# Will this change to a Trainium2 kernel pass its check?

The kernel runs 3 model parts in a row (fnetl, yuan, dsdec) on the 8 cores of one Trainium2 chip. It is written with Tile and Bass and kept as a source tree under src/, which a build step joins into one file. The check builds it, runs it in the instruction-level simulator with the race detector on, and compares the outputs with a reference. The source before the change passes.

## The change

~~~diff
--- a/src/fnetl/stage_norm.py
+++ b/src/fnetl/stage_norm.py
@@ -1,14 +1,12 @@
 from concourse import mybir
 from src.common import fold, norm
 from src.common.constants import vec
-from src.common.layout import zero_tail
 from src.fnetl.config import KD, ROWS
 from src.yuan import enter
 ADD, MULT = mybir.AluOpType.add, mybir.AluOpType.mult
 def run(kit):
     nc, a, pe, act, dve = kit.nc, kit.arena, kit.pe, kit.act, kit.dve
     with kit.section("fnetl_norm") as s:
-        kit.pool.tick(zero_tail(nc.gpsimd, a["WDN"]))
         residual = [a["X1R"][:, 4 * h : 4 * h + 4, :].rearrange("p m t -> p (m t)") for h in range(2)]
         for part in range(2):
             fold.start(kit, part, residual[part])
@@ -37,7 +35,6 @@
         act.tick(nc.scalar.copy(a["Y0R"][:ROWS, :], rows))
         s.ends(act, a["Y0R"])
         s.last()
-        s.ends(kit.pool, a["WDN"])
         s.ends(pe, *a.get("CB", "IDF", "X1R", "VB", "SQ", "SQ2", "ONES_B", "Y0T"))
         s.ends(act, *a.get("VB", "VS", "CV", "SQ", "LNR", "Y0T", "EPS", "SQ2"))
         s.ends(dve, *a.get("VB", "VS", "CV", "LNR", "Y0T", "VECB"))
--- a/src/schedule.py
+++ b/src/schedule.py
@@ -41,6 +41,7 @@
 def yuan(kit):
     a, send = kit.arena, kit.exchange.send
     send(gather(flat(a["ZN"]), a["GZ"][:]), to_root(a["Y0R"][:80, :], a["Y0G"][:], lambda r: a["Y0G"][:, r, :]))
+    prepare.zero_short_block(kit)
     prepare.turn_angles(kit, 0)
     stage_attention.run(kit)
     store(kit, kit.outs[0][:, :].rearrange("(r p) f -> p r f", r=8), a["Y0G"][:])
--- a/src/yuan/prepare.py
+++ b/src/yuan/prepare.py
@@ -1,5 +1,6 @@
 from concourse import mybir
 from src.common.constants import vec
+from src.common.layout import zero_tail
 from src.yuan.config import KZ
 ALU = mybir.AluOpType
 RING = 4
@@ -19,6 +20,11 @@
             kit.act.hold(nc.vector, kit.act.tick(nc.scalar.mul(high, w[:, k + KZ, :], scale)))
             gain = vec(kit, "yuan_g_a")[:, k : k + 1]
             self.added.append(kit.dve.tick(nc.vector.scalar_tensor_tensor(w[:, k, :], w[:, k, :], gain, high, ALU.mult, ALU.add)))
+def zero_short_block(kit):
+    with kit.section("yuan_zero") as s:
+        kit.pool.tick(zero_tail(kit.nc.gpsimd, kit.arena["WDN"]))
+        s.last()
+        s.ends(kit.pool, kit.arena["WDN"])
 def turn_angles(kit, bank):
     nc, a, pe, dve = kit.nc, kit.arena, kit.pe, kit.dve
     with kit.section("yuan_angles") as s:
~~~

## Review

The change moves the zero_tail write on WDN from the fnetl_norm section to a new yuan_zero section after the two sends. Which lines of src/ name WDN or zero_tail, so that its placement, writers and readers can be listed?

~~~text
$ grep -rnE 'WDN|zero_tail' src
src/common/plan.py:75:    "WDN": ("C", 0, (128, 6, 2048), bf),
src/common/layout.py:9:def zero_tail(engine, t):
src/fnetl/stage_norm.py:4:from src.common.layout import zero_tail
src/fnetl/stage_norm.py:11:        kit.pool.tick(zero_tail(nc.gpsimd, a["WDN"]))
src/fnetl/stage_norm.py:40:        s.ends(kit.pool, a["WDN"])
src/dsdec/stage_ffn.py:2:from src.common.layout import cols, zero_tail
src/dsdec/stage_ffn.py:12:        dve.tick(zero_tail(nc.vector, a["HID3"]))
src/dsdec/stage_ffn.py:49:                    w = a["WDN"][:, k, cols(KD // 2 * part + m)]
src/dsdec/stage_ffn.py:57:        s.ends(pe, *a.get("X3T", "GO", "CB", "SQ3", "ONES_B", "WG3", "WU3", "HID3", "WDN"))
src/dsdec/loads.py:28:    wd, src = a["WDN"], ins["dsdec_w_down"]
src/yuan/stage_ffn.py:3:from src.common.layout import cols, zero_tail
src/yuan/stage_ffn.py:12:        pool.tick(zero_tail(nc.gpsimd, a["HID"]))
src/yuan/stage_ffn.py:54:                    nc.tensor.matmul(out, a["WDN"][:, k, cols(m)], a["HID"][:, k, :], start=k == 0, stop=False)
src/yuan/stage_ffn.py:58:                nc.tensor.matmul(out, a["WDN"][half, len(FT) - 1, cols(m)], a["HID"][half, len(FT) - 1, :], start=False, stop=False)
src/yuan/stage_ffn.py:70:        kit.stream.hold(nc.tensor, "WDN")
src/yuan/stage_ffn.py:74:        s.ends(pe, *a.get("HID", "WDN", "XM", "CB"))
src/yuan/loads.py:22:    wd, src = kit.arena["WDN"], kit.ins["yuan_w_down"]
src/yuan/loads.py:23:    out += [Load("WDN", wd, wd[:, k, :], src[128 * k : 128 * k + 128, :]) for k in range(5)]
src/yuan/loads.py:24:    return out + [Load("WDN", wd, wd[at : at + HID - 640, 5, :], src[640:HID, :]) for at in (0, 64)]
~~~

WDN sits at line 75 of src/common/plan.py in region C at offset 0, is loaded in src/yuan/loads.py lines 22 to 24, named in src/dsdec/loads.py line 28, and read by the stage_ffn files of yuan and dsdec. Which other tensors share region C bytes with WDN?

~~~text
$ cat -n src/common/plan.py | sed -n '1,80p'
1	from concourse import mybir
2	bf, f32 = mybir.dt.bfloat16, mybir.dt.float32
3	REGIONS = {
4	    "K": 7552,
5	    "A": 44032,
6	    "B": 32768,
7	    "C": 24576,
8	    "D": 16384,
9	    "F": 27648,
10	    "H": 12288,
11	    "OUT": 10240,
12	    "IN": 10240,
13	    "W1": 2560,
14	    "W2": 6144,
15	    "W6": 4864,
16	    "W7": 1280,
17	    "W8": 1280,
18	    "W9": 1664,
19	    "W11": 4096,
20	    "W12": 768,
21	    "W13": 2304,
22	}
23	PLACES = {
24	    "CB": ("K", 0, (128, 640), bf),
25	    "ONES_B": ("K", 1280, (128, 128), bf),
26	    "IDF": ("K", 1536, (128, 128), f32),
27	    "VECB": ("K", 2048, (128, 108), bf),
28	    "YGA": ("K", 2272, (128, 16), f32),
29	    "EPS": ("K", 2336, (128, 1), f32),
30	    "TURN3": ("K", 2368, (128, 2), bf),
31	    "COS2": ("K", 2400, (128, 320), bf),
32	    "SIN2": ("K", 3040, (128, 320), bf),
33	    "M3": ("K", 3680, (128, 128), bf),
34	    "M3S": ("K", 3936, (128, 64), bf),
35	    "STAT": ("K", 4064, (128, 64), f32),
36	    "LNR": ("K", 4320, (128, 160), f32),
37	    "GCR": ("K", 4960, (3, 512), bf),
38	    "QP": ("K", 5984, (128, 5, 3, 32), bf),
39	    "MASK": ("K", 7488, (128, 1), f32),
40	    "ZERO": ("K", 6976, (128, 256), bf),
41	    "X": ("A", 0, (128, 5, 1024), bf),
42	    "CD": ("A", 10240, (128, 8, 1024), bf),
43	    "SD": ("A", 26624, (128, 8, 1024), bf),
44	    "CT": ("C", 0, (128, 2, 640), bf),
45	    "X1R": ("C", 0, (128, 8, 80), f32),
46	    "CTT": ("C", 2560, (128, 5, 160), bf),
47	    "PT": ("C", 4160, (128, 8, 2, 80), bf),
48	    "XO": ("C", 6720, (128, 1024), bf),
49	    "TABF": ("C", 8768, (128, 512), f32),
50	    "VECR": ("C", 10816, (128, 128), bf),
51	    "CSN": ("C", 11584, (128, 2, 3, 128), bf),
52	    "Y0R": ("C", 13120, (128, 1024), bf),
53	    "H1": ("C", 15360, (128, 4, 640), bf),
54	    "WU1": ("D", 0, (128, 8, 512), bf),
55	    "WD1": ("D", 8192, (128, 4, 1024), bf),
56	    "FOLD": ("H", 0, (128, 4, 256), bf),
57	    "VS": ("W1", 0, (128, 8, 80), f32),
58	    "CV": ("W2", 0, (128, 8, 80), f32),
59	    "SQ": ("W2", 2560, (128, 8, 80), bf),
60	    "X1B0": ("W2", 3840, (128, 4, 80), bf),
61	    "X1B1": ("W2", 4480, (128, 4, 80), bf),
62	    "VB": ("W7", 0, (128, 8, 80), bf),
63	    "Y0T": ("W8", 0, (128, 8, 80), bf),
64	    "Y0G": ("F", 0, (80, 8, 1024), bf),
65	    "OUT0": ("OUT", 0, (128, 8, 320), bf),
66	    "OUT1": ("OUT", 5120, (128, 8, 320), bf),
67	    "IN0": ("IN", 0, (128, 8, 320), bf),
68	    "IN1": ("IN", 5120, (128, 8, 320), bf),
69	    "WG": ("A", 0, (128, 16, 688), bf),
70	    "WU": ("A", 22016, (128, 16, 688), bf),
71	    "WQ": ("B", 0, (128, 16, 256), bf),
72	    "WK": ("B", 8192, (128, 16, 256), bf),
73	    "WV": ("B", 16384, (128, 16, 256), bf),
74	    "WO": ("B", 24576, (128, 2, 2048), bf),
75	    "WDN": ("C", 0, (128, 6, 2048), bf),
76	    "ZN": ("W12", 0, (128, 8, 40), bf),
77	    "GZ": ("IN", 0, (128, 8, 320), bf),
78	    "GZC": ("IN", 5120, (128, 8, 320), bf),
79	    "PTT": ("D", 0, (128, 2, 3, 320), bf),
80	    "V": ("D", 3840, (128, 3, 256), bf),
~~~

Lines 44 to 53 of plan.py put ten other tensors, X1R and Y0R among them, in region C with WDN, which spans 6 * 2048 * 2 = 24576 bytes from 0; H1 ends at 15360 + 4 * 640 * 2 = 20480. What partitions and blocks does zero_tail write, and does it return one instruction that a tick can count?

~~~text
$ cat -n src/common/layout.py | sed -n '1,40p'
1	from src.common.stream import Load
2	def cols(block):
3	    return slice(128 * block, 128 * block + 128)
4	def load(kit, place, name, pieces=1):
5	    a, src = kit.arena[place], kit.ins[name]
6	    blocks = src.shape[0] // 128
7	    whole, step = src[:, :].rearrange("(k p) f -> p k f", k=blocks), blocks // pieces
8	    return [Load(place, a, a[:, i : i + step, :], whole[:, i : i + step, :]) for i in range(0, blocks, step)]
9	def zero_tail(engine, t):
10	    last = t.shape[1] - 1
11	    engine.memset(t[32:64, last, :], 0.0)
12	    return engine.memset(t[64:128, last, :], 0.0)
~~~

layout.py lines 9 to 12 zero partitions 32 to 127 of block 5 and return the second memset. loads.py line 24 loads part of those rows, so hazard one is a load issued before the zeroing. What does a Section reset at entry and list at its end?

~~~text
$ cat -n src/common/section.py | sed -n '1,80p'
1	class Section:
2	    def __init__(self, kit, name):
3	        self.kit, self.done = kit, {}
4	        self.guard = kit.tc.tile_critical(name=name, done=self.done)
5	    def __enter__(self):
6	        for line in self.kit.lines:
7	            line.n = 0
8	        self.kit.arena.touched.clear()
9	        self.kit.arena.used.clear()
10	        self.kit.stream.enter(self)
11	        self.guard.__enter__()
12	        return self
13	    def ends(self, line, *tensors):
14	        self.at(line.sem, line.n, tensors)
15	    def ends_all(self, *lines):
16	        for line in lines:
17	            self.ends(line, *(self.kit.arena.banks[i] for i in sorted(self.kit.arena.touched)))
18	    def at(self, sem, value, tensors):
19	        self.done.setdefault((sem, value), []).extend(t[:] for t in tensors)
20	    def last(self):
21	        for line in self.kit.lines:
22	            if line.n:
23	                line.chain()
24	                line.tick(line.engine.nop())
25	                self.at(line.sem, line.n, ())
26	    def __exit__(self, *exc):
27	        listed = {t.name for tensors in self.done.values() for t in tensors}
28	        missing = {name for name in self.kit.arena.used if self.kit.arena.placed[name].name not in listed}
29	        assert exc[0] or not missing, f"done= leaves out {sorted(missing)}: the section would drain"
30	        for line in self.kit.lines:
31	            assert exc[0] or not line.n or (line.sem, line.n) in self.done, "last() is missing"
32	        return self.guard.__exit__(*exc)
~~~

section.py resets each line count at entry. In what order does yuan/loads.py list the loads, and what stands ahead of the WDN entries?

~~~text
$ cat -n src/yuan/loads.py | sed -n '1,40p'
1	from src.common import layout
2	from src.common.stream import Load
3	from src.yuan.config import HID
4	def angles(kit):
5	    out, csn = [], kit.arena["CSN"]
6	    for c, name in enumerate(("yuan_cos", "yuan_sin")):
7	        src = kit.ins[name]
8	        for half in (slice(0, 64), slice(64, 128)):
9	            out.append(Load("CSN", csn, csn[:120, c, 0:2, half], src[0:240, :].rearrange("(i p) e -> p i e", i=2)))
10	            out.append(Load("CSN", csn, csn[:80, c, 2, half], src[240:320, :]))
11	    return out
12	def plan(kit):
13	    out = []
14	    for place, name in (("WK", "yuan_w_k"), ("WQ", "yuan_w_q"), ("WV", "yuan_w_v")):
15	        out += layout.load(kit, place, name)
16	    out += angles(kit)
17	    wo, src = kit.arena["WO"], kit.ins["yuan_w_o"]
18	    out += [Load("WO", wo, wo[:, h, :], src[128 * h : 128 * h + 128, :]) for h in range(2)]
19	    gate, up = layout.load(kit, "WG", "yuan_w_gate", 4), layout.load(kit, "WU", "yuan_w_up", 4)
20	    for pair in zip(gate, up):
21	        out += pair
22	    wd, src = kit.arena["WDN"], kit.ins["yuan_w_down"]
23	    out += [Load("WDN", wd, wd[:, k, :], src[128 * k : 128 * k + 128, :]) for k in range(5)]
24	    return out + [Load("WDN", wd, wd[at : at + HID - 640, 5, :], src[640:HID, :]) for at in (0, 64)]
~~~

yuan/loads.py lines 12 to 24 put the WDN loads after WG and WU, and CSN, at bytes 11584 to 13120 of region C, before WO. What does exchange.send wait on?

~~~text
$ cat -n src/common/exchange.py | sed -n '1,80p'
1	from typing import NamedTuple
2	from concourse import mybir
3	from concourse.libnrt import PhysicalAddress, get_dma_mask_from_physical, logical_to_physical_core_id
4	CORES = [list(range(8))]
5	ARMS = 128
6	class Part(NamedTuple):
7	    src: object
8	    dst: object
9	    form: dict
10	    slot: object = None
11	def gather(src, dst):
12	    return Part(src, dst, dict(repeat="R p f -> S p R f"))
13	def scatter(src, dst):
14	    return Part(src, dst, dict(rearrange="R p S f -> S p R f"))
15	def to_root(src, dst, slot):
16	    return Part(src, dst, {}, slot)
17	class Exchange:
18	    def __init__(self, tc):
19	        self.tc = tc
20	    def send(self, *parts):
21	        outs = [part.dst for part in parts]
22	        with self.tc.collective(replica_groups=CORES, shared_outs=outs, sems=len(outs)) as cc:
23	            waits = []
24	            for part, arrived in zip(parts, cc.sems):
25	                if part.slot:
26	                    self._to_root(cc, arrived, part)
27	                else:
28	                    waits.append((part, arrived, cc.remote_dma_broadcast_einops(part.dst, part.src, remote_sem=arrived, **part.form)))
29	            for part, arrived, step in waits:
30	                cc.wait_inc(arrived, step, acquire=[part.dst])
31	        self.tc.no_sync_barrier()
32	    def _to_root(self, cc, arrived, part):
33	        for arm in self.tc.SwitchCoreId([mybir.EngineType.Pool], n=ARMS):
34	            rank, root = place_of(arm)
35	            engines = get_dma_mask_from_physical(int(arm), root.phys)
36	            cc.remote_dma(part.slot(rank), part.src, remote_sem=arrived, pid=root.pnc, routing_id=root.rid, dma_engine_mask=engines)
37	            if rank == 0:
38	                cc.wait_inc(arrived, sum(masks_to_root(arm)), acquire=[part.dst])
39	    def on_root(self, engines):
40	        for arm in self.tc.SwitchCoreId(engines, n=ARMS):
41	            if place_of(arm)[0] == 0:
42	                yield arm
43	def place_of(arm):
44	    rank = arm.logical % 8
45	    return rank, PhysicalAddress.from_phys(logical_to_physical_core_id(arm.logical - rank, arm.node_id_4))
46	def masks_to_root(arm):
47	    cores = [logical_to_physical_core_id(arm.logical + r, arm.node_id_4) for r in range(8)]
48	    return [get_dma_mask_from_physical(core, int(arm)).bit_count() for core in cores]
~~~

Hazards to settle: bytes shared with a live tensor of region C, the WDN load losing its wait, and the restart of the pool line's count. Where does the library define tile_critical, collective and no_sync_barrier?

~~~text
$ grep -rnE 'def (tile_critical|collective|no_sync_barrier|SwitchCoreId|remote_dma|wait_inc)\b' lib/concourse
(library or docs, not printed)
~~~

At which lines do the documentation pages speak of tile_critical, no_sync_barrier and done=?

~~~text
$ grep -rnE 'tile_critical|no_sync_barrier|done=' docs
(library or docs, not printed)
~~~

Block 5 at 20480 meets none of the tensors of plan.py lines 44 to 53. docs/trainium-docs/programming-models/02-tile.md has tile_critical at lines 118 to 180. What waits does a section with done= take at entry?

~~~text
$ cat -n docs/trainium-docs/programming-models/02-tile.md | sed -n '116,182p'
(library or docs, not printed)
~~~

For a section with done=, 02-tile.md lines 151 to 157 say that Tile holds an instruction of the body until what came before on its own tensors is done, that tensors which alloc_sbuf_tensor_at put on shared bytes under different names are aliases, whose accesses are ordered like overlapping ones to a single tensor at the edges of a body and in code that is in none, and that the count of a listed semaphore at entry is added to the body's own wait_ge calls. Which sections, feeds and ends does stage_attention.py open after turn_angles?

~~~text
$ cat -n src/yuan/stage_attention.py | sed -n '1,40p'
1	from src.common import evacuate
2	from src.common.layout import cols
3	from src.yuan import attend
4	from src.yuan.config import KD, ROWS
5	def run(kit):
6	    nc, a, pe, act, dve = kit.nc, kit.arena, kit.pe, kit.act, kit.dve
7	    with kit.section("yuan_attention") as s:
8	        kit.warm(s, 7, 5)
9	        mixed = attend.run(kit, s)
10	        kit.stream.feed(until="WU", after=(pe, 2))
11	        act.hold(nc.tensor, mixed)
12	        def product(blocks, outs):
13	            ends = []
14	            for m, out in zip(blocks, outs):
15	                for h in range(2):
16	                    ins = nc.tensor.matmul(out, a["WO"][:, h, cols(m)], a["MIX"][:, h, :], start=h == 0, stop=h == 1)
17	                ends.append(ins)
18	            return ends
19	        evacuate.by_receiver(kit, s, KD, (4, 7, 0, 1, 5, 6), product, per_part=8, tokens=ROWS)
20	        s.last()
21	        s.ends(kit.pool, *a.get("GZ", "GZC"))
22	        s.ends(pe, *a.get("AB", "QK", "V", "P", "PTT", "MIX", "WO", "CB"))
23	        s.ends(act, *a.get("QK", "V", "P", "PTT", "MIX", "STAT"))
24	        s.ends(dve, *a.get("AB", "COS2", "SIN2", "V", "P", "PTT", "STAT"))
25	        s.ends_all(pe, act, dve)
~~~

The feed at stage_attention.py line 10 stops at WU. Which tile.py lines describe release of a send's source?

~~~text
$ grep -rnE 'class TileCollectiveContext|releases? ``in_ap``|local_sem=|source .*(release|overwrit)|in_ap.*(release|free)' lib/concourse/tile.py
(library or docs, not printed)
~~~

The class TileCollectiveContext starts at line 603 of lib/concourse/tile.py. Does the end of a to_root send of Y0R hold a later alias write?

~~~text
$ cat -n lib/concourse/tile.py | sed -n '603,681p'
(library or docs, not printed)
~~~

tile.py lines 632 to 636 give a send without local_sem a Tile completion semaphore. Still open: the scheduler code itself was not read. Does the changed kernel pass the check?

## Verdict

1. The change moves the zeroing of WDN block 5 from fnetl_norm to a new section behind the send of Y0R in schedule.py.
2. Bytes: plan.py puts block 5 of WDN at 20480 to 24576 of region C; H1 ends at 20480, and CSN and Y0R lie below it. The memset touches no byte of CSN.
3. Zero before load: the memset covers rows that yuan/loads.py line 24 loads. The feed in yuan_attention stops at WU (stage_attention.py line 10), and yuan/loads.py lists WDN after WU, so the WDN loads start after it, and 02-tile.md lines 153 to 154 make them wait for the listed WDN value. Before, fnetl_norm gave that value; now yuan_zero does.
4. Y0R: WDN shares its bytes. Before, the first writes of WDN behind the send were the later loads. Now the memset comes ahead of them and likely waits for the send, on the completion semaphore Tile assigns (exchange.py passes no local_sem). The loads stay behind it.
5. Counts: section.py restarts the count of the pool line per section, and for a semaphore listed in done= Tile raises the values of the wait_ge calls in the body by what it has counted on that semaphore before the section; last() makes the nop value 2, and WDN is listed there.
6. The heaviest risk is step 4; the scheduler's handling was not read, so it stays partly open, but the documented alias rule covers it. Expected: a pass, with angles likely later.

Forecast: passes.

## The check

~~~text
tile_stack_fnetl_yuan_dsdec.py: 41 modules, 1780 lines
Relative error of output 0 in the simulator: 2.731e-03
Relative error of output 1 in the simulator: 6.265e-03
Relative error of output 2 in the simulator: 7.225e-03
1 passed
~~~

## What the pass rests on

The check passed with relative errors 2.731e-03, 6.265e-03 and 7.225e-03, so the answer holds. The order chosen is that yuan_zero comes before the WDN loads, since its memset covers rows that yuan/loads.py line 24 fills. With those loads started in yuan_attention and the section moved behind it, do outputs 1 and 2 leave the tolerance?

The zeroing must come before the WDN loads of yuan/loads.py line 24, because zero_tail clears partitions 32 to 127 of block 5, while yuan/loads.py line 24 fills 48 rows from 0 and 48 from 64, with HID taken as 688, the last dimension of WG and WU in plan.py. The patch starts the WDN loads in yuan_attention and puts yuan_zero behind it. Tile still orders the memset behind the load as a write of the same tensor, so no race should arise, but 16 weight rows of the lower copy and all 48 of the upper copy become zero.

~~~diff
--- a/src/schedule.py
+++ b/src/schedule.py
@@ -41,9 +41,9 @@
 def yuan(kit):
     a, send = kit.arena, kit.exchange.send
     send(gather(flat(a["ZN"]), a["GZ"][:]), to_root(a["Y0R"][:80, :], a["Y0G"][:], lambda r: a["Y0G"][:, r, :]))
-    prepare.zero_short_block(kit)
     prepare.turn_angles(kit, 0)
     stage_attention.run(kit)
+    prepare.zero_short_block(kit)
     store(kit, kit.outs[0][:, :].rearrange("(r p) f -> p r f", r=8), a["Y0G"][:])
     scatter_parts(kit)
     yuan_norm.run(kit)
--- a/src/yuan/stage_attention.py
+++ b/src/yuan/stage_attention.py
@@ -7,7 +7,7 @@
     with kit.section("yuan_attention") as s:
         kit.warm(s, 7, 5)
         mixed = attend.run(kit, s)
-        kit.stream.feed(until="WU", after=(pe, 2))
+        kit.stream.feed(until="WDN", after=(pe, 2))
         act.hold(nc.tensor, mixed)
         def product(blocks, outs):
             ends = []
~~~

Wrong values are likely: the kernel should build and run without a race or deadlock, output 0 should keep its error of 2.731e-03, and outputs 1 and 2 likely fail the comparison with the reference.

~~~text
tile_stack_fnetl_yuan_dsdec.py: 41 modules, 1780 lines
Relative error of output 0 in the simulator: 2.731e-03
Relative error of output 1 in the simulator: 8.948e-02
Relative error of output 2 in the simulator: 1.050e-01
E   AssertionError: relative error 8.948055e-02 > 2e-2 in output 1
E   assert 0.0894805469451477 < 0.02
1 failed
~~~

## Why

In src/common/layout.py, zero_tail clears partitions 32 to 127 of the last block of WDN, and src/yuan/loads.py line 24 loads weights into part of those rows. The change moves the zeroing from fnetl_norm to yuan_zero, still ahead of yuan_attention, whose feed stops at WU, before the WDN loads in the list. The changed kernel passed. With that feed extended to WDN and yuan_zero placed behind yuan_attention, output 1 failed at 8.948e-02 against 2e-2, while output 0 kept 2.731e-03. That patch moved both feed and section, and no run isolates the wait for the send of Y0R or the counts of the pool line. In these runs, zeroing WDN ahead of its yuan weight loads held in fnetl_norm and in yuan_zero, and zeroing behind those loads gave wrong values.

Read before the verdict: src/common/plan.py:1-80, src/common/layout.py:1-40, src/common/section.py:1-80, src/yuan/loads.py:1-40, src/common/exchange.py:1-80, docs/trainium-docs/programming-models/02-tile.md:116-182, src/yuan/stage_attention.py:1-40, lib/concourse/tile.py:603-681.
